# Will this change to a Trainium2 kernel pass its check?

The kernel runs 3 model parts in a row (t5enc, olmod, granited) on the 8 cores of one Trainium2 chip. It is written with Tile and Bass and kept as a source tree under src/, which a build step joins into one file. The check builds it, runs it in the instruction-level simulator with the race detector on, and compares the outputs with a reference. The source before the change passes.

## The change

~~~diff
--- a/src/granited/plan.py
+++ b/src/granited/plan.py
@@ -14,6 +14,7 @@
     "gain_g_a": place(H.end - 1216, 1024),
     "own_half": place(H.end - 1280, 64),
     "angles_wide": place(H.end - 1792, 512),
+    "angles": place(H.end - 1920, 128),
     "wgu": places(16384, L.at, F.at, A.at, A.at + 16384),
     "wd": places(8192, F.at + 16384, M.at, C.at, C.at + 8192),
 }
@@ -22,7 +23,7 @@
 PLACES |= pack(
     [Q.whole, (B.at + 16384, B.end)],
     {
-        "kt": 2 * BATCH * KT_PITCH, "rot_q0": 256, "rot_q1": 256, "rot_k": 256, "mask": 64, "ones_d": 256, "eps": 32, "angles": 128,
+        "kt": 2 * BATCH * KT_PITCH, "rot_q0": 256, "rot_q1": 256, "rot_k": 256, "mask": 64, "ones_d": 256, "eps": 32,
         "keep": 256, "swap": 256, "cos_sin": 32, "rot_full": 256, "rep_m": 256, "xt_in": 1024, "x_own": 512,
     },
 )
--- a/src/granited/stages.py
+++ b/src/granited/stages.py
@@ -3,14 +3,12 @@
 from src.granited.attention import new_values, project, rotate, scores, softmax, transpose_weights, weighted_values
 from src.granited.config import BATCH, KCH, LAYERS
 from src.granited.consts import build_constants, build_patterns, build_rotations, gain_tile, transpose_gains, zero_backgrounds
-from src.granited.inputs import load_small
 from src.granited.keys import ALL_BLOCKS, join_kv, key_blocks
 from src.granited.mlp import down, gather_hidden, hidden
 from src.granited.norm import scaled_input
 from src.granited.oproj import gather_mix, project_out
 from src.granited.residual import add_and_gather, finish, own_slice, transpose_input, transpose_own
 def prepare(k):
-    load_small(k)
     build_constants(k)
     build_patterns(k)
     zero_backgrounds(k, ("rot_q0", [P]), ("rot_q1", [P]), ("rot_k", [P]))
--- a/src/olmod/consts.py
+++ b/src/olmod/consts.py
@@ -47,8 +47,9 @@
         out=b[:, 4], in_=b[:, 4], compare_op=ALU.is_ge, fill=1.0, base=SG * GP, pattern=[[0, GP], [-1, SG]], channel_multiplier=-SG
     )
     k.perm_f = k.sb("perm_f", [P, NR, NT, GP], F32)
-    k.perm = k.sb("perm", [P, NR, NT, GP], BF16)
     by_row = k.ident_f[:].rearrange("p (t s i) -> p s t i", t=NT, s=4)[:, :NR]
     nc.gpsimd.tensor_copy(k.perm_f[:], by_row)
-    nc.gpsimd.tensor_copy(k.perm[:], by_row)
+def build_late_constants(k):
+    k.perm = k.sb("perm", [P, NR, NT, GP], BF16)
+    k.nc.vector.tensor_copy(k.perm[:], k.perm_f[:])
 
--- a/src/olmod/plan.py
+++ b/src/olmod/plan.py
@@ -38,11 +38,12 @@
     [(J.at + PAGE, J.end), Q.whole, H.whole],
     {
         "zeros": 1024, "ident_f": 512, "ones_f": 512, "row_b": 1536, "row_g": 1024, "kt_new": 3072, "v_new": 3072,
-        "mask_b": 1280, "qm": 768, "rot": 512, "perm_f": 384, "perm": 192, "mask_a": 64, "eps": 32, "cols": 32,
+        "mask_b": 1280, "qm": 768, "rot": 512, "perm": 192, "cols": 32,
     },
 )
+PLACES |= pack([(E.at + 3072 + 544, E.end)], {"perm_f": 384, "mask_a": 64, "eps": 32})
 PLACES |= pack(
-    [(O.at, O.at + 3072), (S.at, S.end - 1024), (E.at + 3072 + 544, E.end)],
+    [(O.at, O.at + 3072), (S.at, S.end - 1024)],
     {
         "xt": 1536, "sq": 384, "ss_mine": 384, "qkg": 768, "vn": 512, "ss_row": 32, "ss_junk": 384, "scales": 32, "mx": 32, "m": 32,
         "nb": 32, "sums": 32, "den": 32, "diag_den": 384, "rden": 384, "mixt": 192, "ss_a": 32, "r_a": 32, "diag": 96,
--- a/src/schedule.py
+++ b/src/schedule.py
@@ -27,10 +27,10 @@
     t5enc.open_attention(enc)
     t5enc.attend(enc)
     part = encoder_parts(enc)
-    first_loads = lambda: olmo.loads.until("k", behind=enc.last_mm)
     olmod.alloc_x(olmo)
-    t5enc.feed_forward(enc, olmo.xn, first_loads, lambda: columns_to_rows(enc.exchange, olmo.xn, part()))
+    t5enc.feed_forward(enc, olmo.xn, lambda: olmo.loads.take(behind=enc.last_mm), lambda: first_rows(enc, olmo, part))
     encoder_to_olmo(enc, olmo, part)
+    granited_inputs.load_small(gran)
     olmod.project(olmo)
     olmod.attend(olmo, part)
     granited.prepare(gran)
@@ -50,16 +50,19 @@
             t5enc_output.send_output(enc, n)
         return enc.yown[n]
     return part
+def first_rows(enc, olmo, part):
+    columns_to_rows(enc.exchange, olmo.xn, part())
+    olmod_inputs.load_rows(olmo)
+    olmod_consts.build_constants(olmo)
+    olmod_consts.build_attention_constants(olmo)
 def encoder_to_olmo(enc, olmo, part):
     olmod.alloc_landing(olmo)
     t5enc_output.open_outputs(enc, olmo.landing)
     olmo.loads.until("out")
     t5enc_output.send_output(enc, 0)
     part()
-    olmod_inputs.load_rows(olmo)
-    olmod_consts.build_constants(olmo)
     part()
-    olmod_consts.build_attention_constants(olmo)
+    olmod_consts.build_late_constants(olmo)
     enc.nc.scalar.preload_act_table_set("natural_log_exp_and_others")
     olmod.alloc_sends(olmo)
 def olmo_to_granite(enc, olmo, gran):
--- a/src/t5enc/stages.py
+++ b/src/t5enc/stages.py
@@ -119,20 +119,21 @@
     gate_up(k, 0, 2, (1,), third)
     ffn_hidden(k, 0, 2, *third)
     gate_up_whole(k, 0, 3)
+    beside()
     gate_up_whole(k, 0, 4)
+    beside()
     k.exchange.close()
     k.exchange.open([*k.hidall[1], landing], sends=FT + 1, stream="hid")
     last = ffn_banks(k, 0)
     ffn_matmuls(k, 1, 0, "g", last[0])
     rstd_chain(k, 1)
     ffn_matmuls(k, 1, 0, "u", last[1])
+    beside()
     rstd_spread(k, 1)
     ffn_hidden(k, 1, 0, *last)
     for j in range(1, FT):
         gate_up_whole(k, 1, j)
-        if j == 1:
+        if j == 2:
             first_rows()
-        if j == FT - 2:
-            beside()
     k.exchange.close()
 
~~~

## Review

The change moves olmod constants and row loads into the encoder's feed forward, moves granited's load_small before olmod.project, and moves places of angles, perm_f, mask_a and eps. This read asks what order src/schedule.py sets around these steps before the change.

~~~text
$ cat -n src/schedule.py | sed -n '1,80p'
1	from src.common.consts import build_shared
2	from src.common.handover import columns_to_rows
3	from src.common.program import Layer, Program
4	from src.granited import inputs as granited_inputs
5	from src.granited import plan as granited_plan
6	from src.granited import stages as granited
7	from src.granited.config import FREE, GATHERED, START
8	from src.olmod import consts as olmod_consts
9	from src.olmod import inputs as olmod_inputs
10	from src.olmod import output as olmod_output
11	from src.olmod import plan as olmod_plan
12	from src.olmod import stages as olmod
13	from src.t5enc import inputs as t5enc_inputs
14	from src.t5enc import output as t5enc_output
15	from src.t5enc import plan as t5enc_plan
16	from src.t5enc import stages as t5enc
17	from src.t5enc.config import DOWN_PARTS
18	def run(tc, stack, ins, outs):
19	    program = Program(tc, stack)
20	    enc = Layer(program, "t5enc", t5enc_plan.PLACES, t5enc_plan.BANKS, ins, outs[0])
21	    olmo = Layer(program, "olmod", olmod_plan.PLACES, olmod_plan.BANKS, ins, outs[1])
22	    gran = Layer(program, "granited", granited_plan.PLACES, granited_plan.BANKS, ins, outs[2])
23	    enc.loads, olmo.loads, gran.loads = t5enc_inputs.load_list(enc), olmod_inputs.load_list(olmo), granited_inputs.load_list(gran)
24	    stack.enter_context(tc.manual_schedule())
25	    build_shared(program)
26	    t5enc.start(enc)
27	    t5enc.open_attention(enc)
28	    t5enc.attend(enc)
29	    part = encoder_parts(enc)
30	    first_loads = lambda: olmo.loads.until("k", behind=enc.last_mm)
31	    olmod.alloc_x(olmo)
32	    t5enc.feed_forward(enc, olmo.xn, first_loads, lambda: columns_to_rows(enc.exchange, olmo.xn, part()))
33	    encoder_to_olmo(enc, olmo, part)
34	    olmod.project(olmo)
35	    olmod.attend(olmo, part)
36	    granited.prepare(gran)
37	    olmod.feed_forward(olmo, part, lambda rest: gran.loads.take(START - FREE if rest else FREE))
38	    olmo_to_granite(enc, olmo, gran)
39	    gran.loads.beside = t5enc_output.store_outputs(enc, enc.nc.sync)
40	    granited.run(gran, olmo.res)
41	    for layer in (enc, olmo, gran):
42	        layer.loads.close()
43	def encoder_parts(enc):
44	    t5enc_output.alloc_outputs(enc)
45	    parts = iter(range(len(DOWN_PARTS)))
46	    def part():
47	        n = next(parts)
48	        t5enc_output.down_part(enc, n)
49	        if n:
50	            t5enc_output.send_output(enc, n)
51	        return enc.yown[n]
52	    return part
53	def encoder_to_olmo(enc, olmo, part):
54	    olmod.alloc_landing(olmo)
55	    t5enc_output.open_outputs(enc, olmo.landing)
56	    olmo.loads.until("out")
57	    t5enc_output.send_output(enc, 0)
58	    part()
59	    olmod_inputs.load_rows(olmo)
60	    olmod_consts.build_constants(olmo)
61	    part()
62	    olmod_consts.build_attention_constants(olmo)
63	    enc.nc.scalar.preload_act_table_set("natural_log_exp_and_others")
64	    olmod.alloc_sends(olmo)
65	def olmo_to_granite(enc, olmo, gran):
66	    def while_scattered():
67	        t5enc_output.settle_outputs(enc)
68	        granited.while_scattered(gran)
69	    packed = olmod.finish(olmo, while_scattered, lambda: granited.while_gathered(gran))
70	    gran.loads.take(GATHERED, behind=packed)
71	    granited.open_layers(gran)
72	    olmod_output.store(olmo, olmo.nc.scalar)
~~~

This read asks where src/olmod/plan.py places each tile before the change, in the named regions E, J, Q, H, O and S.

~~~text
$ cat -n src/olmod/plan.py | sed -n '1,80p'
1	from src.common.arena import pack, place, places
2	from src.common.spans import A, B, C, D, E, F, H, I, J, K, L, M, N, O, Q, S
3	from src.olmod.config import NG
4	PAGE = 4096
5	def _pages(span):
6	    return [span.at + PAGE * g for g in range(span.size // PAGE)]
7	_KEYS = _pages(L) + _pages(K) + _pages(D)
8	assert len(_KEYS) == NG
9	PLACES = {
10	    "wqkv": places(8192, I.at, N.at, M.at),
11	    "k": places(PAGE, *_KEYS),
12	    "v": places(PAGE, *_KEYS),
13	    "kt": place(F.at, PAGE, 6),
14	    "wo": place(I.at, 8192),
15	    "z_mine": place(I.at + PAGE, PAGE),
16	    "gate": places(8192, F.at, F.at + 16384, L.at, K.at),
17	    "up": places(8192, F.at + 8192, M.at, L.at + 8192, K.at + 8192),
18	    "down": place(A.at, 8192, 3),
19	    "down_f": place(B.at, PAGE),
20	    "down_q": place(B.at + PAGE, 2048, 2),
21	    "x1n": place(B.at + 2 * PAGE, PAGE),
22	    "res": place(B.at + 3 * PAGE, 2048),
23	    "sg": place(B.at + 4 * PAGE, PAGE),
24	    "xn": place(J.at, PAGE),
25	    "gains": place(S.end - 1024, 1024),
26	    "d_mine": place(E.at + 3072, 544),
27	    "e": place(N.at, 4352),
28	    "et": place(N.at + 4352, 3264),
29	    "x1t": place(N.at, 1536),
30	    "mt_all": place(N.at + 1536, 1536),
31	    "junk": place(N.at + 3072, 256, 2),
32	    "hidt": place(N.at + 3584, 384, 2),
33	}
34	PLACES |= pack(
35	    [C.whole], {"ss_all": 384, "a_all": 4096, "b_all": 4160, "z_all": 4096, "d_all": 2080, "a_mine": 512, "b_mine": 544, "ss_m": 32}
36	)
37	PLACES |= pack(
38	    [(J.at + PAGE, J.end), Q.whole, H.whole],
39	    {
40	        "zeros": 1024, "ident_f": 512, "ones_f": 512, "row_b": 1536, "row_g": 1024, "kt_new": 3072, "v_new": 3072,
41	        "mask_b": 1280, "qm": 768, "rot": 512, "perm_f": 384, "perm": 192, "mask_a": 64, "eps": 32, "cols": 32,
42	    },
43	)
44	PLACES |= pack(
45	    [(O.at, O.at + 3072), (S.at, S.end - 1024), (E.at + 3072 + 544, E.end)],
46	    {
47	        "xt": 1536, "sq": 384, "ss_mine": 384, "qkg": 768, "vn": 512, "ss_row": 32, "ss_junk": 384, "scales": 32, "mx": 32, "m": 32,
48	        "nb": 32, "sums": 32, "den": 32, "diag_den": 384, "rden": 384, "mixt": 192, "ss_a": 32, "r_a": 32, "diag": 96,
49	        "ss_parts": 32, "hid": (1024, 2),
50	    },
51	)
52	BANKS = {
53	    "tp": (7, 5, 6),
54	    "b": (0, 1, 2, 3, 4),
55	}
~~~

The schedule gave the order: olmod rows and constants followed the second part, and granited.prepare followed olmod.attend. This search asks for the byte limits of the spans.

~~~text
$ grep -rnE . src/common/spans.py
1:from dataclasses import dataclass
2:@dataclass(frozen=True)
3:class Span:
4:    at: int
5:    size: int
6:    @property
7:    def end(self):
8:        return self.at + self.size
9:    @property
10:    def whole(self):
11:        return self.at, self.end
12:_NEXT = [0]
13:def _span(size):
14:    at = _NEXT[0]
15:    _NEXT[0] += size
16:    return Span(at, size)
17:A = _span(24576)
18:B = _span(20480)
19:C = _span(16384)
20:D = _span(8192)
21:E = _span(4096)
22:F = _span(24576)
23:G = _span(12288)
24:H = _span(3072)
25:I = _span(8192)
26:J = _span(6144)
27:K = _span(24576)
28:L = _span(16384)
29:M = _span(12288)
30:N = _span(8192)
31:O = _span(6144)
32:Q = _span(10752)
33:S = _span(5984)
34:SHARED = _span(512)
35:SBUF_BYTES = 212832
36:assert _NEXT[0] == SBUF_BYTES, _NEXT
~~~

The olmod plan showed perm_f, mask_a and eps in the J, Q, H pack before the change. This read asks which encoder tiles lie in the regions J, Q, H, E and S.

~~~text
$ cat -n src/t5enc/plan.py | sed -n '1,80p'
1	from src.common.arena import pack, place, places
2	from src.common.spans import A, B, C, D, E, F, G, H, I, J, K, M, N, O, Q, S
3	from src.t5enc.config import FT, HALF, T, TT, ZW
4	_QKV = C.at + 4096
5	_MIX = F.at
6	assert J.end == K.at == _MIX + 54272
7	PLACES = {
8	    "xraw": place(A.at, 24576),
9	    "mixall": place(A.at, 12288, 2),
10	    "xgT": place(B.at, 24576),
11	    "wd": place(B.at, 20480),
12	    "wk": place(_QKV, 4096, 2),
13	    "wq": place(_QKV + 8192, 4096, 2),
14	    "wv": place(_QKV + 16384, 8192),
15	    "x1all": places(12288, M.at, C.at),
16	    "gs": place(_QKV + 8192, 4 * HALF, 2),
17	    "us": place(_QKV + 11264, 4 * HALF, 2),
18	    "ge": place(_QKV + 14336, 4 * HALF, 2),
19	    "hid": place(_QKV + 17408, 2 * HALF, 4),
20	    "yown": place(E.at, 512, 8),
21	    "kT": place(_MIX, 3072),
22	    "qT": place(_MIX + 3072, 3072),
23	    "v": place(_MIX + 6144, 3072),
24	    "Z": place(_MIX + 9216, 2 * ZW, 4),
25	    "SB": place(_MIX + 20480, 4 * T, 3),
26	    "P": place(_MIX + 29696, 2 * T, 4),
27	    "PT": place(_MIX + 35840, 4 * TT * HALF, 2),
28	    "warm": place(_MIX + 20480, 1024),
29	    "junk": place(_MIX + 23552, 1536),
30	    "junk2": place(_MIX + 35840, 1536),
31	    "hidall": places(6144, *(F.at + 6144 * j for j in range(FT)), *(A.at + 6144 * j for j in range(FT - 1)), F.at + 6144 * FT),
32	    "Rh": place(H.at, 3072),
33	    "wg": place(K.at, 20480),
34	    "wu": place(K.at + 20480, 15360),
35	    "wu_late": place(K.at + 35840, 5120),
36	    "wo": place(N.at, 8192),
37	}
38	PLACES |= pack(
39	    [(O.at, S.end)],
40	    {
41	        "xsl": 3072, "x1res": 3072, "mix": 3072, "x1g": 3072, "R": 3072, "sq": (768, 2), "flip": 256, "gT": 64, "gT2": 32,
42	        "gv": 256, "gv2": 512, "ss": 96, "ms": 32, "rstd": 32, "rstdh": 32, "hi": (32, 2), "lo": (32, 2), "mhalf": 32,
43	        "total": 32, "ssown": 1536, "ssall0": 1536, "nmax": (32, 4), "rsum": (32, 4), "probe": 32, "newton": (32, 3),
44	    },
45	)
46	assert PLACES["sq"].slots[-1] + 768 == Q.end and D.end == E.at and G.end == H.at
47	PLACES["ssall"] = places(1536, *PLACES.pop("ssall0").slots, *PLACES["R"].slots)
48	BANKS = {
49	    "warm": (2,),
50	    "gains": (3, 4),
51	    "R": (4, 5),
52	    "kq0": (0, 1, 2, 3),
53	    "xT": (4, 5, 6, 7),
54	    "acc": (7, 6),
55	    "S": (0, 2),
56	    "PT": (4, 5),
57	    "ss": (6, 4),
58	    "tot": (7,),
59	    "ffn": (0, 1, 2, 3),
60	    "down": (4, 5, 6, 5, 3, 3),
61	}
~~~

The plans do not show what the encoder does in feed_forward. This read asks what stands in the first part of src/t5enc/stages.py.

~~~text
$ cat -n src/t5enc/stages.py | sed -n '1,80p'
1	from src.common.matmul import Fillers, warm_pe
2	from src.common.types import BF16, CORES, F32, P
3	from src.t5enc.attention import Unit, mix
4	from src.t5enc.config import FT, HALF, PAIRS, T, TH, TT
5	from src.t5enc.ffn import ffn_banks, ffn_hidden, ffn_matmuls, gate_up, gate_up_whole
6	from src.t5enc.inputs import copy_own_columns, load_gains, setup_constants
7	from src.t5enc.norm import (
8	    combine_statistics, row_squares, rstd_chain, rstd_spread, setup_statistics, spread_statistics, square_sums,
9	    transpose_second_gains,
10	)
11	from src.t5enc.oproj import finish_x1, oproj_part
12	from src.t5enc.project import alloc_qkv, evac_k, evac_q, project_kq, project_v, stream_x
13	def start(k):
14	    k.PT, k.y1, k.sq = {}, {}, {}
15	    load_gains(k)
16	    k.loads.until("ffn")
17	    setup_constants(k)
18	    warm_pe(k, 8, k.warm)
19	    setup_statistics(k)
20	    row_squares(k, 0, range(TT), k.nc.scalar)
21	    alloc_qkv(k)
22	    acc = stream_x(k)
23	    combine_statistics(k)
24	    k.loads.take()
25	    fill = k.fill = Fillers()
26	    fill.add(project_kq(k, "k", 0))
27	    for h, budget in enumerate((1.6, 0.8)):
28	        fill.run(budget)
29	        spread_statistics(k, h, h)
30	        evac_k(k, acc["k", h], 0, h)
31	        evac_q(k, acc["q", h], 0, h)
32	    fill.drain()
33	    transpose_second_gains(k)
34	    copy_own_columns(k)
35	def open_attention(k):
36	    k.mixown = k.sb("mix", [P, PAIRS, T], BF16)
37	    k.mixall = [k.sb("mixall", [P, PAIRS, CORES, HALF], BF16, slot=h) for h in range(2)]
38	    k.x1all = [k.sb("x1all", [P, 2, CORES, HALF], BF16, slot=0), None]
39	    k.x1g = k.sb("x1g", [P, 2, T], BF16)
40	    k.x1res = k.sb("x1res", [P, 2, T], BF16)
41	    k.ssall = [k.sb("ssall", [CORES, 2, HALF], BF16, slot=h) for h in range(2)]
42	    k.exchange.open([*k.mixall, k.x1all[0], k.ssall[0]], sends=7)
43	    k.at_rank0 = k.nc.sync.partition_id() == 0
44	def attend(k):
45	    fill = k.fill
46	    order = [(half, pair, col) for half in range(2) for pair in range(PAIRS) for col in range(TH)]
47	    u = [Unit(k, i, pair, half, col) for i, (half, pair, col) in enumerate(order)]
48	    def step(i, budget=0.0):
49	        u[i].scores()
50	        if i >= 2:
51	            u[i - 2].transpose()
52	        u[i].softmax()
53	        if i >= 1:
54	            u[i - 1].normalize()
55	        fill.run(budget)
56	    fill.add(project_kq(k, "k", 1))
57	    fill.add(project_kq(k, "q", 0))
58	    for tt in range(TT):
59	        fill.add(project_v(k, tt))
60	    for i, budget in enumerate((3.2, 3.2, 4.2, 4.2, 1.8, 0.0)):
61	        step(i, budget)
62	    fill.drain()
63	    u[4].transpose()
64	    mix(k, 0, 0)
65	    fill.add(project_kq(k, "q", 1))
66	    u[5].normalize()
67	    u[6].scores()
68	    u[6].bias_max()
69	    fill.run(0.8)
70	    u[5].transpose()
71	    u[6].exp()
72	    fill.run(0.8)
73	    mix(k, 1, 0)
74	    probe = k.sb("probe", [P, 1], BF16)
75	    k.loads.take(behind=k.nc.gpsimd.tensor_copy(probe[:], k.mixall[0][:, 1, CORES - 1, 0:1]))
76	    u[7].scores()
77	    u[7].softmax()
78	    u[6].normalize()
79	    fill.drain()
80	    step(8)
~~~

The first part of src/t5enc/stages.py stops before feed_forward. This read asks what feed_forward does around the two callbacks beside and first_rows before the change.

~~~text
$ cat -n src/t5enc/stages.py | sed -n '80,145p'
80	    step(8)
81	    step(9)
82	    for m in range(2):
83	        oproj_part(k, 0, m, 0)
84	        oproj_part(k, 0, m, 1)
85	        finish_x1(k, 0, m)
86	        step(10 + m)
87	    square_sums(k, 0)
88	    mix(k, 0, 1)
89	    k.Rh = k.sb("Rh", [P, T], F32)
90	    u[10].transpose()
91	    u[11].normalize()
92	    first, second = k.first_ffn = ffn_banks(k, 0), ffn_banks(k, 1)
93	    ffn_matmuls(k, 0, 0, "g", first[0], (0,))
94	    ffn_matmuls(k, 0, 1, "g", second[0], (0,))
95	    u[11].transpose()
96	    ffn_matmuls(k, 0, 0, "u", first[1], (0,))
97	    mix(k, 1, 1)
98	    ffn_matmuls(k, 0, 1, "u", second[1], (0,))
99	    rstd_chain(k, 0)
100	    k.exchange.close()
101	def feed_forward(k, landing, beside, first_rows):
102	    k.hidall = [[k.sb("hidall", [P, CORES, HALF], BF16, slot=FT * half + j) for j in range(FT)] for half in range(2)]
103	    k.x1all[1] = k.sb("x1all", [P, 2, CORES, HALF], BF16, slot=1)
104	    k.exchange.open([*k.hidall[0], k.x1all[1], k.ssall[1]], sends=8)
105	    first, second = k.first_ffn
106	    ffn_matmuls(k, 0, 0, "g", first[0], (1,))
107	    k.loads.take(behind=k.last_mm)
108	    ffn_matmuls(k, 0, 0, "u", first[1], (1,))
109	    gate_up(k, 0, 1, (1,), second)
110	    rstd_spread(k, 0)
111	    ffn_hidden(k, 0, 0, *first)
112	    ffn_hidden(k, 0, 1, *second)
113	    for m in range(2):
114	        for pair in range(2):
115	            oproj_part(k, 1, m, pair)
116	        finish_x1(k, 1, m)
117	    third = gate_up(k, 0, 2, (0,))
118	    square_sums(k, 1)
119	    gate_up(k, 0, 2, (1,), third)
120	    ffn_hidden(k, 0, 2, *third)
121	    gate_up_whole(k, 0, 3)
122	    gate_up_whole(k, 0, 4)
123	    k.exchange.close()
124	    k.exchange.open([*k.hidall[1], landing], sends=FT + 1, stream="hid")
125	    last = ffn_banks(k, 0)
126	    ffn_matmuls(k, 1, 0, "g", last[0])
127	    rstd_chain(k, 1)
128	    ffn_matmuls(k, 1, 0, "u", last[1])
129	    rstd_spread(k, 1)
130	    ffn_hidden(k, 1, 0, *last)
131	    for j in range(1, FT):
132	        gate_up_whole(k, 1, j)
133	        if j == 1:
134	            first_rows()
135	        if j == FT - 2:
136	            beside()
137	    k.exchange.close()
~~~

The schedule showed load_rows and load_list of olmod in use. This read asks how src/olmod/inputs.py orders its loads, and which tiles load_rows writes.

~~~text
$ cat -n src/olmod/inputs.py | sed -n '1,80p'
1	from src.common.stream import KIB, Load, LoadList, by_partition, row
2	from src.common.types import BF16, D, F32, P
3	from src.olmod.config import B, DC, FL, HD, HL, NG, NJ, NL
4	PIECE = 4 * KIB
5	def load_list(k):
6	    k.kc, k.vc, k.wg, k.wu = [], [], [None] * DC, [None] * DC
7	    k.wd, k.wd_tiles = [[None] * 4 for _ in range(2)], [[], []]
8	    k.wqkv = []
9	    units = [("w", lambda name=name: _projection(k, name)) for name in ("w_q", "w_k", "w_v")]
10	    units += [("k", lambda g=g: _cache(k, "k", g)) for g in range(NG)]
11	    units += [("out", lambda: _out(k))]
12	    units += [("v", lambda g=g: _cache(k, "v", g)) for g in range(NG)]
13	    units += [("mlp", lambda n=n: _mlp(k, n)) for n in range(4)]
14	    units += [("down", lambda: _down(k)), ("down", lambda: _last_down(k))]
15	    return LoadList(k.stream, k.name, units, PIECE)
16	def _projection(k, name):
17	    k.wqkv.append(k.sb("wqkv", [P, DC, NL], BF16))
18	    return [Load(k.wqkv[-1], by_partition(k.ins[name], DC), piece=2 * KIB)]
19	def _cache(k, which, g):
20	    flat = k.ins[f"{which}_past"].rearrange("b h s e -> (b h s e)").rearrange("(g p f) -> p g f", g=NG, p=P)
21	    t = k.sb(which, [P, NJ * HD], BF16, slot=g)
22	    (k.kc if which == "k" else k.vc).append(t)
23	    return [Load(t, flat[:, g, :])]
24	def load_rows(k):
25	    k.row_b = k.sb("row_b", [1, 6, P], BF16)
26	    k.row_g = k.sb("row_g", [1, 2, NL], BF16)
27	    moves = []
28	    for i, name in enumerate(("cos", "sin")):
29	        moves += [Load(k.row_b, k.ins[name][:, :], part=k.row_b[:, i, 64 * h : 64 * h + 64]) for h in range(2)]
30	    for i, name in ((2, "g_qn"), (4, "g_kn")):
31	        moves.append(Load(k.row_b, k.ins[name][:].rearrange("(o h e) -> o h e", o=1, h=HL), part=k.row_b[:, i : i + 2, :]))
32	    moves += [Load(k.row_g, row(k.ins[name]), part=k.row_g[:, i, :]) for i, name in enumerate(("g_a2", "g_m2"))]
33	    k.stream.small("olmod_rows", moves, k.nc.scalar)
34	def _out(k):
35	    k.wo = k.sb("wo", [P, DC, NL], BF16)
36	    return [Load(k.wo, by_partition(k.ins["w_o"], DC))]
37	def _mlp(k, n):
38	    loads = []
39	    for place, chunks in (("gate", k.wg), ("up", k.wu)):
40	        t = k.sb(place, [P, 4, FL], BF16, slot=n)
41	        chunks[4 * n : 4 * n + 4] = [t[:, c, :] for c in range(4)]
42	        loads.append(Load(t, by_partition(k.ins[f"w_{place}"], DC)[:, 4 * n : 4 * n + 4, :]))
43	    return loads
44	def _down_rows(k):
45	    return k.ins["w_down"].rearrange("(h p f) n -> h p f n", h=2, f=4)
46	def _down_blocks(k, place, half, f0, n):
47	    t = k.sb(place, [P, n, D], BF16)
48	    k.wd_tiles[half].append(t)
49	    for f in range(n):
50	        cols = t[:, f, :].rearrange("p (n q k) -> p n q k", n=2, q=2)
51	        k.wd[half][f0 + f] = [[cols[:, n, q, :] for q in range(2)] for n in range(2)]
52	    return Load(t, _down_rows(k)[half][:, f0 : f0 + n, :], piece=4 * KIB)
53	def _down(k):
54	    return [_down_blocks(k, "down", half, f0, 2) for half, f0 in ((0, 0), (0, 2), (1, 0))]
55	def _last_down(k):
56	    loads = [_down_blocks(k, "down_f", 1, 2, 1)]
57	    last = [k.sb("down_q", [P, 2, 512], BF16, slot=q) for q in range(2)]
58	    cut = _down_rows(k)[1][:, 3, :].rearrange("p (n q k) -> p n q k", n=2, q=2)
59	    k.wd_tiles[1] += last
60	    k.wd[1][3] = [[last[q][:, n, :] for q in range(2)] for n in range(2)]
61	    k.x1n = k.sb("x1n", [P, 4, NL], F32)
62	    k.res = k.sb("res", [P, 4, NL], BF16)
63	    k.sg = k.sb("sg", [B, 2, FL // 2], F32)
64	    return loads + [Load(last[q], cut[:, :, q, :]) for q in range(2)]
~~~

The plans show t5enc yown covers all of E (8 x 512), and Rh all of H, so perm_f, mask_a and eps would lie in yown slot 7. This read asks what src/t5enc/output.py stores in yown and when.

~~~text
$ cat -n src/t5enc/output.py | sed -n '1,80p'
1	from src.common.matmul import accumulate
2	from src.common.pipeline import Pipeline
3	from src.common.types import BF16, CORES, F32, P
4	from src.t5enc.config import DC, DOWN_PARTS, FT, OUTPUT_PIECES, T, TH
5	def alloc_outputs(k):
6	    k.yall = k.nc.dram_tensor("t5enc_rows", [T, CORES - 1, DC], BF16)
7	    k.yown, k.down_done = [], []
8	def open_outputs(k, landing):
9	    k.exchange.open([k.yall, *landing], sends=2 + len(landing), stream="out")
10	    k.exchange.ready(landing)
11	def down_part(k, n):
12	    nc = k.nc
13	    tt, q0, q1 = DOWN_PARTS[n]
14	    half, i = divmod(tt, TH)
15	    wd = k.wd[:].rearrange("p i (q m) -> p i m q", m=2)
16	    acc = k.ps("down", [P, 2, q1 - q0], F32, slot=n)
17	    own = k.sb("yown", [P, 2 * (q1 - q0)], BF16, slot=n)
18	    with Pipeline(k, f"down_{n}") as pipe:
19	        pipe.done("summed", *k.hidall[half], k.wd, k.x1res, k.const["ident"])
20	        pipe.done("stored", acc, own)
21	        hidden = [
22	            (k.hidall[half][j][:, r, i * P : (i + 1) * P], wd[:, r * FT + j, :, q0:q1]) for j in range(FT) for r in range(CORES)
23	        ]
24	        accumulate(nc, acc[:], hidden, stop=False)
25	        for m in range(2):
26	            residual = (k.x1res[:, m, tt * P : (tt + 1) * P], k.const["ident"][:, q0:q1])
27	            last = accumulate(nc, acc[:, m, :], [residual], start=False, stop=m == 1)
28	        pipe.signal(last, "summed")
29	        pipe.wait(nc.vector, "summed")
30	        pipe.signal(nc.vector.tensor_copy(own[:].rearrange("t (q m) -> t m q", m=2), acc[:]), "stored")
31	    k.yown.append(own)
32	    k.down_done.append(pipe.section)
33	def send_output(k, n):
34	    tt, q0, q1 = DOWN_PARTS[n]
35	    rows, cols = slice(tt * P, (tt + 1) * P), slice(2 * q0, 2 * q1)
36	    k.exchange.to_rank0(lambda rank: k.yall[rows, rank - 1, cols], k.yown[n][:])
37	    k.nc.scalar.dma_start(out=k.out[rows, cols], in_=k.yown[n][:])
38	def settle_outputs(k):
39	    k.exchange.settle_rank0(k.yall[:])
40	def store_outputs(k, queue):
41	    flat = k.yall[:].rearrange("t r d -> t (r d)")
42	    def piece(rows):
43	        kw = dict(cond=k.at_rank0, bounds_check="skip_entire_dma")
44	        return lambda: queue.dma_start(out=k.out[rows, DC:], in_=flat[rows], **kw)
45	    n = T // OUTPUT_PIECES
46	    return [piece(slice(n * i, n * (i + 1))) for i in range(OUTPUT_PIECES)]
~~~

The hazards to weigh: E tail against yown, H against Rh, Q tiles against t5enc mix, x1g, R and sq, and the load queue order. The stages file shows rstd_chain and rstd_spread of half 1 ahead of first_rows. This read asks which of sq, R, Rh and ssall they read in src/t5enc/norm.py.

~~~text
$ cat -n src/t5enc/norm.py | sed -n '1,80p'
1	from src.common.exchange import STACK
2	from src.common.matmul import accumulate
3	from src.common.norms import rsqrt_newton, rsqrt_pow, split, spread_columns, square_rows, sum_partitions
4	from src.common.transpose import columns, transposes
5	from src.common.types import ALU, BF16, CORES, D, F32, I32, P
6	from src.t5enc.config import DC, EPS, HALF, KT, SQUARE_GROUPS, T, TH, TT
7	def setup_statistics(k):
8	    k.junk2 = k.sb("junk2", [P, 3, DC], BF16)
9	    k.ss = k.sb("ss", [P, 3, TT], F32)
10	    k.junk = k.sb("junk", [P, 3, DC], BF16)
11	def row_squares(k, g, tiles, engine):
12	    a, b = SQUARE_GROUPS[g]
13	    junk = k.junk2 if engine is k.nc.vector else k.junk
14	    for tt in tiles:
15	        square_rows(k.nc, k.ss[:, g, tt : tt + 1], k.xraw[:, a:b, tt, :], junk[:, 0 : b - a, :], engine, 1.0 / D)
16	def transpose_gains(k):
17	    nc = k.nc
18	    gp = k.ps("gains", [P, KT], BF16, slot=0)
19	    transposes(nc, gp[:].unsqueeze(1), [k.gv[:]], k.const["ident"])
20	    k.gT = k.sb("gT", [P, KT], F32)
21	    nc.vector.tensor_copy(k.gT[:], gp[:])
22	def transpose_second_gains(k):
23	    nc = k.nc
24	    gp = k.ps("gains", [P, 2, 2], BF16, slot=1)
25	    transposes(nc, gp[:, :, 0:1], columns(k.gv2, 2), k.const["ident"])
26	    k.gT2 = k.sb("gT2", [P, 2], F32)
27	    nc.vector.tensor_copy(k.gT2[:], gp[:, :, 0])
28	def split_rstd(k, rstd, n, slot=0):
29	    hi, lo = (k.sb(name, [P, n], BF16, slot=slot) for name in ("hi", "lo"))
30	    split(k.nc, hi[:], lo[:], rstd)
31	    return hi, lo
32	def spread_rstd(k, pair, out, bank):
33	    rp = k.ps("R", [P, TH, P], F32, slot=bank)
34	    spread_columns(k.nc, rp, pair, k.const["ident"][:])
35	    k.nc.scalar.copy(out, rp[:].rearrange("p a b -> p (a b)"))
36	def early_statistics(k):
37	    k.early = k.sb("total", [P, TT], F32)
38	    k.nc.vector.tensor_tensor(out=k.early[:], in0=k.ss[:, 0, :], in1=k.ss[:, 1, :], op=ALU.add)
39	def combine_statistics(k):
40	    k.R = k.sb("R", [P, T], F32)
41	    k.rstd = k.sb("rstd", [P, TT], F32)
42	    ms = k.sb("ms", [P, TT], F32)
43	    k.nc.vector.scalar_tensor_tensor(out=ms[:], in0=k.early[:], scalar=EPS, in1=k.ss[:, 2, :], op0=ALU.add, op1=ALU.add)
44	    k.rstd_pairs = []
45	    for h in range(2):
46	        cols = slice(h * TH, (h + 1) * TH)
47	        rsqrt_pow(k, k.rstd[:, cols], ms[:, cols], k.mhalf[:, 0:TH])
48	        k.rstd_pairs.append(split_rstd(k, k.rstd[:, cols], TH, slot=h))
49	def spread_statistics(k, h, bank):
50	    spread_rstd(k, k.rstd_pairs[h], k.R[:, h * HALF : (h + 1) * HALF], bank)
51	def square_sums(k, half):
52	    sp = k.ps("ss", [1, HALF], F32, slot=half)
53	    sum_partitions(k.nc, sp[:], [k.sq[half, m][:] for m in range(2)], k.const["ones"][:, 0:1])
54	    own = k.sb("ssown", [1, 2, HALF], BF16)
55	    split(k.nc, own[:, 0, :], own[:, 1, :], sp[:])
56	    flat = lambda t: t[:].rearrange("r c t -> r (c t)")
57	    k.exchange.gather(flat(k.ssall[half]), flat(own), STACK)
58	def rstd_chain(k, half):
59	    tp = k.ps("tot", [P, TH], F32)
60	    for i in range(TH):
61	        rows = [k.ssall[half][:, c, i * P : (i + 1) * P] for c in range(2)]
62	        accumulate(k.nc, tp[:, i : i + 1], [(row, k.const["ones"][0:CORES, 0:1]) for row in rows])
63	    ms = k.sb("ms", [P, TH], F32)
64	    k.nc.vector.tensor_scalar(out=ms[:], in0=tp[:], scalar1=1.0 / D, scalar2=EPS, op0=ALU.mult, op1=ALU.add)
65	    rstd = k.sb("rstdh", [P, TH], F32)
66	    rsqrt_newton(k, rstd, ms[:], *(k.sb("newton", [P, TH], dtype, slot=i) for i, dtype in enumerate((I32, F32, F32))))
67	    k.rstdh_pair = split_rstd(k, rstd[:], TH)
68	def rstd_spread(k, half):
69	    spread_rstd(k, k.rstdh_pair, k.Rh[:, half * HALF : (half + 1) * HALF], 0)
~~~

The stages file calls gate_up_whole before and after first_rows, and ffn_hidden itself only before it. This read asks whether src/t5enc/ffn.py reads Rh or x1g after that place.

~~~text
$ cat -n src/t5enc/ffn.py | sed -n '1,80p'
1	from src.common.activation import gated
2	from src.common.matmul import accumulate
3	from src.common.types import ACT, BF16, CORES, F32, P
4	from src.t5enc.config import FT, HALF
5	def ffn_banks(k, j):
6	    return [k.ps("ffn", [P, HALF], F32, slot=2 * j + i) for i in range(2)]
7	def ffn_matmuls(k, half, j, which, acc, parts=(0, 1)):
8	    def weights(i):
9	        if which == "g":
10	            return k.wg[:, i, j::FT]
11	        return k.wu[:, i, j::FT] if i < 12 else k.wu_late[:, i - 12, j::FT]
12	    for m in parts:
13	        pairs = [(weights(2 * r + m), k.x1all[half][:, m, r, :]) for r in range(CORES)]
14	        k.last_mm = accumulate(k.nc, acc[:], pairs, start=m == 0, stop=m == 1)
15	def ffn_hidden(k, half, j, gate, up):
16	    scratch = [k.sb(name, [P, HALF], F32)[:] for name in ("ge", "gs", "us")]
17	    hid = k.sb("hid", [P, HALF], BF16)
18	    gated(k.nc, hid[:], gate[:], up[:], ACT.Gelu_apprx_tanh, scratch, k.Rh[:, half * HALF : (half + 1) * HALF])
19	    k.exchange.gather(k.hidall[half][j][:], hid[:])
20	def gate_up(k, half, j, parts=(0, 1), accs=None):
21	    accs = accs or ffn_banks(k, j)
22	    for which, acc in zip("gu", accs):
23	        ffn_matmuls(k, half, j, which, acc, parts)
24	    return accs
25	def gate_up_whole(k, half, j):
26	    ffn_hidden(k, half, j, *gate_up(k, half, j))
~~~

Rh is read by ffn_hidden up to the last j of half 1, and the new first_rows writes perm_f, mask_a and eps in E instead of H. The output file shows one yown slot for each down part. This read asks how many entries DOWN_PARTS has and how wide they are, which decides whether yown slot 7 is ever written.

~~~text
$ cat -n src/t5enc/config.py | sed -n '1,50p'
1	from src.common.types import D, EVERY, OWN, P
2	T = 768
3	TT = T // P
4	KT = D // P
5	HALF = T // 2
6	TH = HALF // P
7	E = 64
8	DC = OWN
9	PAIRS = 2
10	FT = 5
11	ZW = T + (TT - 1) * P
12	EPS = 1e-06
13	SQUARE_GROUPS = ((0, 2), (2, 5), (5, 8))
14	WEIGHT_CUTS = (0, 2, 4, 8, 12, 16)
15	OUTPUT_PIECES = 8
16	DOWN_PARTS = tuple((tt, 0, P) for tt in range(TT))
17	def input_shard_spec():
18	    columns = (None, EVERY)
19	    return {
20	        "w_q": columns, "w_k": columns, "w_v": columns, "w_o": columns,
21	        "pos_bias": (EVERY, None),
22	        "g_m": (EVERY,),
23	        "w_gate": columns, "w_up": columns, "w_down": columns,
24	    }
~~~

Six down parts leave yown slots 6 and 7 unused, so the E tail is clear of yown. This read asks how src/t5enc/oproj.py produces and sends x1g and uses sq, since kt_new, v_new, mask_b and qm overwrite them.

~~~text
$ cat -n src/t5enc/oproj.py | sed -n '1,50p'
1	from src.common.matmul import accumulate
2	from src.common.types import ACT, ALU, BF16, CORES, F32, P
3	from src.t5enc.config import HALF, TH
4	def oproj_part(k, half, m, pair):
5	    if pair == 0:
6	        k.y1[half, m] = k.ps("acc", [P, HALF], F32)
7	    acc = k.y1[half, m]
8	    parts = [(k.wo[:, 2 * r + pair, m::2], k.mixall[half][:, pair, r, :]) for r in range(CORES)]
9	    k.last_mm = accumulate(k.nc, acc[:], parts, start=pair == 0, stop=False)
10	    if pair == 1:
11	        for i in range(TH):
12	            rows = (k.xsl[:, half * TH + i, m::2], k.const["ident"][:])
13	            accumulate(k.nc, acc[:, i * P : (i + 1) * P], [rows], start=False, stop=i == TH - 1)
14	def finish_x1(k, half, m):
15	    nc = k.nc
16	    acc = k.y1[half, m]
17	    cols = slice(half * HALF, (half + 1) * HALF)
18	    own = k.x1g[:, m, cols]
19	    nc.vector.tensor_scalar(out=own, in0=acc[:], scalar1=k.gT2[:, m : m + 1], scalar2=None, op0=ALU.mult)
20	    k.exchange.gather(k.x1all[half][:, m, :, :], own)
21	    sq = k.sb("sq", [P, HALF], BF16, slot=m)
22	    nc.scalar.activation(sq[:], acc[:], ACT.Square)
23	    nc.scalar.copy(k.x1res[:, m, cols], acc[:])
24	    k.sq[half, m] = sq
~~~

oproj.py shows x1g sent by gather at line 20. One point stays open: what guards x1g once kt_new and v_new overwrite it earlier.

## Verdict

1. The change issues the three olmod w loads singly and earlier, builds olmod rows and constants at j 2 of half 1, loads granited rows before olmod.project, and moves perm_f, mask_a, eps and angles.
2. E tail: perm_f, mask_a and eps take E+3616 to E+4096. DOWN_PARTS has six parts of 512 bytes, so yown ends at E+3072, and d_mine ends at E+3616. Closed.
3. H: Rh is read until the last ffn_hidden. perm is written after it. olmod ends at H+736; angles takes H+1152 to H+1280, below angles_wide. Closed.
4. Q: row_b to qm start at O.end+0, past x1res, over mix, x1g, R (with ssall slot 1) and sq. square_sums(1) and rstd_chain(1) stand ahead of first_rows. Closed for sq and ssall.
5. w loads: w_q in I follows mix(1,1), w_k in N follows oproj of half 1, w_v in M follows gate_up_whole(0,4), the last reader of x1all[0].
6. The exchange still makes FT+1 sends; part 0 stays on bank 4. After the three takes, k is the next unit.
7. Open: no line read shows what guards the send source x1g when kt_new and v_new overwrite it inside the hid collective. Its collective is closed by then, and Tile likely orders the write. This weighs most, and likely holds.

Forecast: passes.

## The check

~~~text
tile_stack_t5enc_olmod_granited.py: 49 modules, 2320 lines
Relative error of output 0 in the simulator: 3.908e-03
Relative error of output 1 in the simulator: 6.238e-03
Relative error of output 2 in the simulator: 7.130e-03
1 passed
~~~

## What the pass rests on

The check passed, with relative errors of 3.908e-03, 6.238e-03 and 7.130e-03; those lines do not show what guards x1g. The safety likely rests on perm in H being written after Rh dies. This search asks which engine reads Rh in gated.

~~~text
$ grep -rnE . src/common/activation.py
1:from src.common.types import ACT, ALU, AX
2:def row_max(nc, out, scores, **kw):
3:    nc.vector.tensor_reduce(out=out, in_=scores, axis=kw.pop("axis", AX.X), op=ALU.max, **kw)
4:def exp_rows(nc, out, scores, shift, sums=None, scale=1.0):
5:    kw = {} if sums is None else {"accum_out": sums}
6:    nc.scalar.activation(out, scores, ACT.Exp, bias=shift, scale=scale, **kw)
7:def scale_rows(nc, out, rows, factor):
8:    nc.vector.tensor_scalar(out=out, in0=rows, scalar1=factor, scalar2=None, op0=ALU.mult)
9:def gated(nc, out, gate, up, act, scratch, scale=None):
10:    active, *scaled = scratch
11:    if scale is not None:
12:        nc.vector.tensor_tensor(out=scaled[0], in0=gate, in1=scale, op=ALU.mult)
13:        gate = scaled[0]
14:    nc.scalar.activation(active, gate, act)
15:    if scale is not None:
16:        nc.vector.tensor_tensor(out=scaled[1], in0=up, in1=scale, op=ALU.mult)
17:        up = scaled[1]
18:    nc.vector.tensor_tensor(out=out, in0=active, in1=up, op=ALU.mult)
~~~

This search asks what the docs on Tile state about tiles placed by offset that overlap, and about a wait for a tile slot or release when an older tile is still to be read.

~~~text
$ grep -rnE 'offset=|overlap|tile slot|waits? for .*release' docs/trainium-docs/programming-models/02-tile.md
(library or docs, not printed)
~~~

gated reads Rh as its scale on the vector engine, and the Tile page says of overlapping tiles placed with offset= in a pool that the first write of one is held until those written before it on its bytes are used for the last time. Is the late place of build_late_constants what keeps that wait from closing a cycle?

perm stays in H, at bytes 512 to 704, inside Rh. Its write by nc.vector.tensor_copy stands in build_late_constants, after the feed forward, so every read of Rh in gated precedes it. Called from first_rows at j 2 instead, the copy must wait for the last use of Rh, yet the vector engine still has to read Rh in ffn_hidden for j 3 and 4, behind that copy in its own order. The wait and the engine order form a cycle, so Tile's scheduler should find a deadlock at the build.

~~~diff
--- a/src/schedule.py
+++ b/src/schedule.py
@@ -55,6 +55,7 @@
     olmod_inputs.load_rows(olmo)
     olmod_consts.build_constants(olmo)
     olmod_consts.build_attention_constants(olmo)
+    olmod_consts.build_late_constants(olmo)
 def encoder_to_olmo(enc, olmo, part):
     olmod.alloc_landing(olmo)
     t5enc_output.open_outputs(enc, olmo.landing)
@@ -62,7 +63,6 @@
     t5enc_output.send_output(enc, 0)
     part()
     part()
-    olmod_consts.build_late_constants(olmo)
     enc.nc.scalar.preload_act_table_set("natural_log_exp_and_others")
     olmod.alloc_sends(olmo)
 def olmo_to_granite(enc, olmo, gran):
~~~

Likely a deadlock at the build, before the cores run: Tile's scheduler should stop with the perm tile or its vector copy waiting for the release of Rh, whose later reads on the vector engine stand behind it.

~~~text
tile_stack_t5enc_olmod_granited.py: 49 modules, 2320 lines
E   concourse.bass_interp.DeadlockException: Deadlock detected!
E   Tile olmod_perm_369_2160 (needed by I-2161, InstTensorCopy from src/olmod/consts.py:54) is waiting for a slot of tag 'olmod_perm_369' (without tag= or offset=, a tile's tag is its name) of pool 'arena' (bufs=1); live tiles on the bytes of that tag's free slots: t5enc_Rh_261_1465.
E   If tiles on the same bytes must be live at the same time, give one of them other bytes, for example with offset= or a larger ring window.
Core 0 deadlocked waiting for tile slot olmod_perm_369_2160 (space=SB, bytes=24576, tag=Some("olmod_perm_369_arena_95")) in I-2161
(cores stuck: [0]; every core's waits and its program are in check.log)
1 failed
~~~

## Why

In src/olmod/plan.py the changed kernel keeps perm in H, on bytes of the encoder's Rh, and moves perm_f, mask_a and eps to the tail of E, past d_mine and the six yown slots in use. first_rows builds these three at j 2, while build_late_constants writes perm after t5enc.feed_forward, whose ffn_hidden calls read Rh on the vector engine. With that vector copy moved into first_rows, ahead of the reads for j 3 and 4, Tile's scheduler stopped at the build: perm waited for its slot, and Rh was the live tile named. The runs do not isolate the E placements, the earlier loads, or what guards x1g against kt_new and v_new. In these runs, writing perm after the last ffn_hidden held, and its vector copy ahead of the reads of Rh for j 3 and 4 deadlocked.

Read before the verdict: src/schedule.py:1-80, src/olmod/plan.py:1-80, src/t5enc/plan.py:1-80, src/t5enc/stages.py:1-80, src/t5enc/stages.py:80-145, src/olmod/inputs.py:1-80, src/t5enc/output.py:1-80, src/t5enc/norm.py:1-80, src/t5enc/ffn.py:1-80, src/t5enc/config.py:1-50, src/t5enc/oproj.py:1-50.
